# Will this change to a Trainium2 kernel pass its check?

The kernel runs 3 model parts in a row (aimv2, helium, llama1b) on the 8 cores of one Trainium2 chip. It is written with Tile and Bass and kept as a source tree under src/, which a build step joins into one file. The check builds it, runs it in the instruction-level simulator with the race detector on, and compares the outputs with a reference. The source before the change passes.

## The change

~~~diff
--- a/src/aimv2/outproj.py
+++ b/src/aimv2/outproj.py
@@ -3,21 +3,18 @@
 from src.common.columns import column
 from src.common.dims import ACT, F32, P
 from src.common.exchange import SPREAD
-from src.common.pipeline import Job
+from src.common.matmul import accumulate
 from src.common.message import send_squares
 from src.common.transpose import copy_out
 def project(kit, t):
     arena = kit.arena
     mix, w, msg = arena("a.mix_all", t), arena("a.w_o"), arena("a.x1_msg", t)
     bank = arena.bank(OUT, [P, P], F32)
-    pairs = [(arena("a.xr")[:, t, :], kit.const.eye[:])]
-    job = Job(bank, bank[:], pairs + [(w[:, k, :], mix[:, k, :]) for k in range(KD)])
-    sq, x1, scalar = arena("a.sq", t), arena("a.x1", t), kit.nc.scalar
-    job.to("act", lambda: scalar.activation(msg[:], bank[:], ACT.Copy, scale=column(kit, "aimv2_g_m")), msg, arena("g.columns1"))
-    job.to("act", lambda: scalar.activation(sq[:], bank[:], ACT.Square), sq)
-    job.to("dve", lambda: copy_out(kit, x1[:], bank[:], "dve"), x1)
-    kit.pipelines.run("project", [job])
+    accumulate(kit, bank[:], [(arena("a.xr")[:, t, :], kit.const.eye[:])] + [(w[:, k, :], mix[:, k, :]) for k in range(KD)])
+    kit.nc.scalar.activation(msg[:], bank[:], ACT.Copy, scale=column(kit, "aimv2_g_m"))
     kit.exchange.send(arena("a.x1_all", t)[:], msg[:], SPREAD)
+    kit.nc.scalar.activation(arena("a.sq", t)[:], bank[:], ACT.Square)
+    copy_out(kit, arena("a.x1", t)[:], bank[:], "dve")
 def sums(kit, t):
     send_squares(kit, kit.arena("a.sq", t), kit.arena("a.sums", t), kit.arena("a.x1_sums", t), SUMS)
 
--- a/src/aimv2/plan.py
+++ b/src/aimv2/plan.py
@@ -65,10 +65,10 @@
     Buffer("f.hid", (KH, LEAD), BF16, "f.activate", "f.down"),
     Buffer("f.y", (KD, LEAD), BF16, "f.sum_y", "l.gather"),
 ]
-IN, QK, V = (0, 1, 2, 5), (3, 4), (5, 2)
-SCORE, PT, MIX = (6, 7), (0, 1), (5, 2)
+IN, QK, V = (0, 1, 2, 5), (3, 4, 6, 7), (0, 1)
+SCORE, PT, MIX = (2, 5), (6, 7), (3, 4)
 OUT, SUMS = (0,), (1,)
 GATE, UP, HIDT, DOWN = (3, 4), (5,), (1,), (0, 1)
 FOLD, ROWS = (1,), (6, 7)
-F_PARTS, F_SUM, F_ROOT, F_GATE, F_UP, F_DOWN = (3, 4), (6,), (7,), (3,), (4,), (6, 7)
+F_PARTS, F_SUM, F_ROOT, F_GATE, F_UP, F_DOWN = (0, 1), (6,), (7,), (3,), (4,), (6, 7)
 
--- a/src/common/columns.py
+++ b/src/common/columns.py
@@ -12,7 +12,7 @@
 BUFFERS += [Buffer(f"g.{name}.bf16", (m, 8), BF16, START, "g.turn") for name, m in SPREAD_GAINS.items()]
 BUFFERS += [Buffer(f"g.{name}", (m, 8), F32, "g.turn", END) for name, m in SPREAD_GAINS.items()]
 def load(kit, group):
-    rows, at, queue = kit.arena(f"g.rows{group}"), 0, kit.nc.sync
+    rows, at, queue = kit.arena(f"g.rows{group}"), 0, kit.nc.sync if group else kit.nc.gpsimd
     for name, n in GROUPS[group]:
         values = kit.ins[name]
         if len(values.shape) == 1:
--- a/src/common/exchange.py
+++ b/src/common/exchange.py
@@ -25,25 +25,26 @@
         self.completions += self.tc.nc.gpsimd.remote_dma_broadcast_local_sem_inc
     def send_home(self, dst, src, apart=False):
         slots = [self.free.pop(0) for _ in range(CORES)] if apart else [self.free.pop(0)] * CORES
-        each = HOME_ENGINES.bit_count()
+        each = HOME_ENGINES.bit_count() * len(src)
         for arm in self.tc.SwitchCoreId([mybir.EngineType.Pool], n=NODE):
             rank = arm.logical % CORES
             home = get_cc_xor_peer_info(arm.logical, rank)
-            self.cc.remote_dma(
-                dst[rank],
-                src,
-                remote_sem=slots[rank],
-                pid=home.peer_pid,
-                routing_id=home.peer_routing_id,
-                dma_engine_mask=HOME_ENGINES,
-                local_sem=self.done,
-            )
+            for to, piece in zip(dst[rank], src):
+                self.cc.remote_dma(
+                    to,
+                    piece,
+                    remote_sem=slots[rank],
+                    pid=home.peer_pid,
+                    routing_id=home.peer_routing_id,
+                    dma_engine_mask=HOME_ENGINES,
+                    local_sem=self.done,
+                )
             if rank == 0 and apart:
-                for one, part in zip(slots, dst):
-                    self.cc.wait_inc(one, each, acquire=[part])
+                for one, parts in zip(slots, dst):
+                    self.cc.wait_inc(one, each, acquire=parts)
             elif rank == 0:
-                self.cc.wait_inc(slots[0], CORES * each, acquire=dst)
-        self.sources.append(src)
+                self.cc.wait_inc(slots[0], CORES * each, acquire=[part for parts in dst for part in parts])
+        self.sources += src
         self.completions += each
     def finish(self):
         self.cc.wait_inc(self.done, self.completions, acquire_for_writing=self.sources, block_collective=True)
--- a/src/common/stream.py
+++ b/src/common/stream.py
@@ -1,5 +1,5 @@
 from src.common.order import wait_for
-RING = 12
+RING = 4
 class Stream:
     def __init__(self, kit, lists):
         self.kit, self.issued = kit, 0
--- a/src/helium/outproj.py
+++ b/src/helium/outproj.py
@@ -1,7 +1,7 @@
 from src.common.dims import CORES, F32, P
 from src.common.pipeline import Job
 from src.common.transpose import copy_out
-from src.helium.config import HEADS, KO, Y, source
+from src.helium.config import HEADS, KO, source
 from src.helium.plan import OUT
 def project(kit, i):
     arena = kit.arena
@@ -13,10 +13,8 @@
     job = Job(bank, bank[:], pairs).to("act", lambda: copy_out(kit, y[:], bank[:], "act"), y)
     kit.pipelines.run("project", [job])
 def send(kit, i):
-    slots = [kit.arena("h.y_all", i)[:, r] for r in range(CORES)]
-    kit.exchange.send_home(slots, kit.arena("h.y", i)[:])
+    every, mine = kit.arena("h.y_all", i), kit.arena("h.y", i)
+    kit.exchange.send_home([[every[:, m, r, :] for m in range(2)] for r in range(CORES)], [mine[:, m, :] for m in range(2)])
 def write(kit, i):
-    for m in range(2):
-        rows = kit.outs[1][i * P : (i + 1) * P, m * Y : (m + 1) * Y].rearrange("p (r c) -> p r c", c=P)
-        kit.nc.sync.dma_start(rows, kit.arena("h.y_all", i)[:, :, m, :])
+    kit.nc.sync.dma_start(kit.outs[1][i * P : (i + 1) * P, :], kit.arena("h.y_all", i)[:].rearrange("p m r c -> p (m r c)"))
 
--- a/src/helium/plan.py
+++ b/src/helium/plan.py
@@ -5,7 +5,7 @@
 from src.helium.config import E, FEW, HEADS, KD, KO, QKV, TILES, Y
 RECEIVED = [
     Buffer("h.mix_all", (CORES, HEADS, P), BF16, START, "h.project", TILES),
-    Buffer("h.y_all", (CORES, 2, P), BF16, START, END, TILES),
+    Buffer("h.y_all", (2, CORES, P), BF16, START, END, TILES),
 ]
 AT_HOME = ("h.y_all",)
 BUFFERS = RECEIVED + [
--- a/src/llama1b/outproj.py
+++ b/src/llama1b/outproj.py
@@ -11,8 +11,8 @@
         for k in range(SLOTS):
             accumulate(kit, bank[:, m * SLOTS + k, :], [(arena("l.w_o", g * 2 + m)[:, k::SLOTS], mixT[:, g, :]) for g in range(2)])
     copy_out(kit, part[:], bank[:], "dve")
-    slots = [arena("l.part_all")[:, r, :] for r in range(CORES)]
-    kit.exchange.send_home(slots, part[:].rearrange("p c t -> p (c t)"), apart=True)
+    slots = [[arena("l.part_all")[:, r, :]] for r in range(CORES)]
+    kit.exchange.send_home(slots, [part[:].rearrange("p c t -> p (c t)")], apart=True)
 def add_up(kit):
     arena = kit.arena
     parts, x, yT, y = arena("l.part_all"), arena("l.x"), arena("l.yT"), arena("l.y")
--- a/src/order.py
+++ b/src/order.py
@@ -1,42 +1,31 @@
 ORDER = [
-    ("consts.first",), ("load", 4, False), ("columns", 0), ("load", 3, False), ("core",), ("load", 1, False),
-    ("columns", 1), ("load", 4, False), ("zero", 0), ("zero", 1), ("zero", 2), ("zero", 3), ("open",), ("warm", 9, 7),
-    ("g.turn", 0), ("a.squares", 0), ("a.squares", 1), ("a.squares", 2), ("a.squares", 3), ("warm", 2, 7),
-    ("a.root", 0), ("a.scale", 0), ("a.root", 1), ("a.scale", 1), ("a.turn", 0, 0, "dve"), ("a.root", 2),
-    ("a.scale", 2), ("a.turn", 0, 1, "dve"), ("warm", 2, 7), ("a.turn", 1, 1, "act"), ("a.root", 3), ("a.scale", 3),
-    ("a.turn", 1, 0, "dve"), ("a.residual",), ("warm", 1, 7), ("a.turn", 2, 1, "act"), ("a.turn", 2, 0, "dve"),
-    ("a.query_key", 1, 0, "act"), ("a.turn", 3, 1, "act"), ("a.turn", 3, 0, "dve"), ("a.query_key", 1, 1, "act"),
-    ("a.query_key", 0, 1, "act"), ("a.query_key", 1, 2, "act"), ("a.query_key", 1, 3, "act"),
-    ("a.values", 0, "act"), ("f.scores",), ("a.values", 1, "dve"), ("a.values", 2, "dve"), ("a.values", 3, "dve"),
-    ("f.turn_p",), ("a.query_key", 0, 2, "act"), ("f.mix",), ("a.scores", 1), ("f.project",), ("a.query_key", 0, 3, "act"),
-    ("load", 4), ("a.norm", 1), ("a.turn_p", 1, "dve"), ("a.scores", 2), ("a.mix", 1), ("a.query_key", 0, 0, "act"),
-    ("load", 3), ("a.norm", 2), ("a.turn_p", 2, "dve"), ("a.scores", 3), ("a.mix", 2), ("g.turn", 1), ("load", 2),
-    ("a.norm", 3), ("a.turn_p", 3, "act"), ("a.scores", 0), ("a.mix", 3), ("consts.rest",), ("load", 2), ("a.norm", 0),
-    ("a.turn_p", 0, "dve"), ("a.mix", 0), ("h.diagonals",), ("warm", 4, 0), ("load", 2),
-    ("f.sum_x1", 1), ("f.root",), ("f.gate",), ("f.scale",), ("f.up",), ("a.project", 1), ("f.activate",), ("f.down",),
-    ("a.sums_x1", 1), ("load", 2), ("a.project", 2), ("a.sums_x1", 2), ("h.fold", 0, "act"), ("a.project", 3),
-    ("a.sums_x1", 3), ("load", 2), ("h.fold", 1, "dve"), ("h.fold", 2, "act"), ("a.project", 0), ("a.sums_x1", 0),
-    ("load", 2), ("h.fold", 3, "dve"), ("h.fold", 4, "act"), ("h.fold", 5, "dve"), ("h.fold", 6, "act"), ("h.fold", 7, "dve"),
-    ("h.first.tables",),
-    ("a.root_x1", 1), ("f.sum_y",), ("h.first.query_key",), ("h.first.values",), ("h.first.root",), ("h.first.swap",),
-    ("a.gate", 1), ("h.first.scale",), ("h.first.rotate",), ("h.first.attend",), ("a.up", 1), ("a.activate", 1),
-    ("h.first.mix",), ("a.root_x1", 2), ("h.first.project",), ("a.finish", 1), ("load", 2), ("a.gate", 2), ("a.turn_hid", 1),
-    ("a.activate", 2), ("a.down", 1), ("a.up", 2), ("load", 2), ("a.finish", 2), ("a.root_x1", 3), ("a.gate", 3), ("a.turn_hid", 2),
-    ("a.activate", 3), ("a.down", 2), ("a.up", 3), ("load", 2), ("a.finish", 3), ("l.turn_keys", 0, "dve"), ("l.turn_keys", 1, "act"),
-    ("a.turn_hid", 3), ("a.down", 3), ("load", 2),
-    ("l.gather",), ("l.root",), ("l.multiply",), ("l.turn_keys", 2, "act"), ("l.scale",), ("l.turn_keys", 3, "dve"),
-    ("l.turn_keys", 4, "act"), ("a.fold", 1), ("a.sums_y", 1), ("l.turn_keys", 5, "dve"), ("l.rotate",), ("l.turn_keys", 6, "act"),
-    ("l.turn_keys", 7, "dve"), ("l.spread",), ("load", 3), ("a.fold", 2), ("a.sums_y", 2), ("l.score",), ("l.softmax",), ("load", 3),
-    ("a.root_x1", 0), ("a.gate", 0), ("a.fold", 3), ("a.sums_y", 3), ("a.activate", 0), ("load", 2),
-    ("l.turn",), ("l.own",), ("a.up", 0), ("a.finish", 0), ("h.root", 0), ("h.multiply", 0), ("l.mix",), ("load", 2), ("h.rotate", 0), ("a.turn_hid", 0),
-    ("l.project",), ("a.down", 0),
-    ("h.root", 1), ("h.multiply", 1), ("h.turn", 0), ("h.scores", 0, 0), ("h.scores", 0, 1), ("h.rotate", 1), ("h.norm", 0, 0),
-    ("h.norm", 0, 1), ("h.turn_p", 0, 0, "act"), ("h.turn_p", 0, 1, "dve"), ("h.root", 2), ("h.multiply", 2), ("h.turn", 1),
-    ("h.mix", 0), ("h.send_mix", 0), ("h.scores", 1, 0), ("h.scores", 1, 1), ("h.rotate", 2), ("h.norm", 1, 0), ("h.norm", 1, 1),
-    ("h.turn_p", 1, 0, "act"), ("h.turn_p", 1, 1, "dve"), ("h.turn", 2), ("h.mix", 1), ("h.send_mix", 1), ("h.scores", 2, 0),
-    ("h.scores", 2, 1), ("h.norm", 2, 0), ("h.norm", 2, 1), ("h.turn_p", 2, 0, "act"), ("h.turn_p", 2, 1, "dve"), ("h.mix", 2),
-    ("h.send_mix", 2), ("a.fold", 0), ("a.rows", 1, "act"), ("l.add_up",), ("h.project", 0), ("h.send", 0), ("a.rows", 2, "act"),
-    ("h.project", 1), ("h.send", 1), ("a.rows", 3, "act"), ("h.write", 0), ("h.project", 2), ("h.send", 2), ("a.rows", 0, "act"),
-    ("h.write", 1), ("h.write", 2),
+    ("consts.first",), ("columns", 0), ("load", 7, False), ("core",), ("load", 1, False), ("columns", 1), ("load", 4, False),
+    ("zero", 0, "act"), ("zero", 1, "dve"), ("zero", 2, "dve"), ("zero", 3, "dve"), ("open",), ("warm", 10, 7),
+    ("a.squares", 0), ("a.squares", 1), ("a.squares", 2), ("a.squares", 3), ("a.root", 0), ("g.turn", 0), ("warm", 2, 7),
+    ("a.scale", 0), ("a.root", 1), ("a.turn", 0, 0, "dve"), ("a.scale", 1), ("warm", 2, 7), ("a.root", 2), ("a.turn", 0, 1, "dve"),
+    ("a.scale", 2), ("a.turn", 1, 1, "act"), ("a.root", 3), ("a.turn", 1, 0, "dve"), ("a.residual",), ("warm", 1, 7),
+    ("a.scale", 3), ("a.query_key", 1, 0, "dve"), ("a.turn", 2, 1, "act"), ("a.turn", 2, 0, "dve"), ("a.query_key", 1, 1, "dve"),
+    ("a.turn", 3, 1, "act"), ("a.turn", 3, 0, "dve"), ("a.values", 0, "dve"), ("a.values", 1, "dve"), ("a.query_key", 1, 2, "dve"),
+    ("a.query_key", 0, 1, "act"), ("a.query_key", 1, 3, "act"), ("a.values", 2, "dve"),
+    ("f.scores",), ("a.values", 3, "dve"), ("a.scores", 1), ("a.query_key", 0, 2, "act"), ("f.turn_p",), ("f.mix",), ("a.scores", 2),
+    ("a.query_key", 0, 3, "act"), ("f.project",), ("a.norm", 1), ("load", 4), ("a.turn_p", 1, "dve"), ("a.query_key", 0, 0, "act"),
+    ("a.scores", 3), ("a.mix", 1), ("a.norm", 2), ("load", 2), ("a.turn_p", 2, "dve"), ("a.scores", 0), ("a.mix", 2), ("a.norm", 3), ("load", 2),
+    ("a.turn_p", 3, "act"), ("a.norm", 0), ("g.turn", 1), ("a.mix", 3), ("a.turn_p", 0, "dve"), ("load", 2), ("a.mix", 0), ("consts.rest",),
+    ("h.diagonals",), ("load", 3),
+    ("a.project", 1), ("f.sum_x1", 1), ("h.fold", 0, "act"), ("f.root",), ("a.sums_x1", 1), ("a.project", 2), ("f.gate",), ("f.scale",), ("f.up",), ("load", 2),
+    ("a.sums_x1", 2), ("h.fold", 1, "act"), ("f.activate",), ("a.project", 3), ("h.fold", 2, "dve"), ("f.down",), ("a.sums_x1", 3), ("load", 2),
+    ("a.project", 0), ("a.sums_x1", 0), ("h.fold", 3, "dve"), ("h.fold", 4, "act"), ("load", 2),
+    ("a.root_x1", 1), ("a.gate", 1), ("a.up", 1), ("a.activate", 1), ("h.fold", 5, "act"), ("h.fold", 6, "dve"), ("a.finish", 1), ("h.fold", 7, "act"), ("h.first.tables",), ("a.root_x1", 2), ("a.gate", 2),
+    ("a.turn_hid", 1), ("a.activate", 2), ("f.sum_y",), ("a.down", 1), ("h.first.query_key",), ("a.up", 2), ("a.finish", 2), ("h.first.root",), ("h.first.swap",), ("h.first.values",), ("load", 2),
+    ("a.root_x1", 3), ("a.gate", 3), ("h.first.scale",), ("h.first.rotate",), ("a.turn_hid", 2), ("a.activate", 3), ("h.first.attend",), ("a.down", 2), ("a.up", 3), ("h.first.mix",), ("load", 2),
+    ("a.finish", 3), ("h.first.project",), ("l.turn_keys", 0, "dve"), ("a.turn_hid", 3), ("l.turn_keys", 1, "act"), ("load", 2), ("a.down", 3), ("a.fold", 1),
+    ("l.turn_keys", 2, "act"), ("l.turn_keys", 3, "dve"), ("a.sums_y", 1), ("load", 3), ("a.root_x1", 0), ("a.gate", 0), ("a.fold", 2), ("a.activate", 0), ("a.up", 0), ("a.sums_y", 2), ("a.finish", 0),
+    ("l.turn_keys", 4, "act"), ("a.fold", 3), ("l.turn_keys", 5, "dve"), ("a.turn_hid", 0), ("a.sums_y", 3), ("a.down", 0), ("load", 3),
+    ("h.root", 0), ("h.multiply", 0), ("l.gather",), ("h.rotate", 0), ("l.turn_keys", 6, "act"), ("l.root",), ("l.multiply",), ("l.scale",), ("h.root", 1), ("h.multiply", 1), ("h.turn", 0), ("l.rotate",),
+    ("h.scores", 0, 0), ("h.scores", 0, 1), ("l.turn_keys", 7, "act"), ("l.spread",), ("h.norm", 0, 0), ("h.norm", 0, 1), ("h.rotate", 1), ("l.score",), ("h.turn_p", 0, 0, "act"), ("h.turn_p", 0, 1, "act"), ("load", 3),
+    ("l.softmax",), ("h.root", 2), ("h.multiply", 2), ("h.mix", 0), ("h.send_mix", 0), ("h.turn", 1), ("h.scores", 1, 0), ("h.scores", 1, 1), ("l.turn",), ("l.own",), ("h.norm", 1, 0), ("h.norm", 1, 1), ("l.mix",), ("h.turn_p", 1, 0, "act"), ("h.turn_p", 1, 1, "dve"), ("load", 3),
+    ("l.project",), ("h.rotate", 2), ("h.mix", 1), ("h.send_mix", 1), ("a.fold", 0), ("a.rows", 1, "act"), ("h.turn", 2), ("h.scores", 2, 0), ("h.scores", 2, 1), ("a.rows", 2, "act"), ("h.norm", 2, 0), ("h.norm", 2, 1),
+    ("h.turn_p", 2, 0, "act"), ("h.turn_p", 2, 1, "dve"), ("h.project", 0), ("h.send", 0), ("h.mix", 2), ("h.send_mix", 2), ("a.rows", 3, "act"), ("l.add_up",), ("h.project", 1), ("h.send", 1), ("a.rows", 0, "act"), ("h.write", 0),
+    ("h.project", 2), ("h.send", 2), ("h.write", 1), ("h.write", 2),
 ]
 
--- a/src/received.py
+++ b/src/received.py
@@ -1,12 +1,17 @@
 from src.aimv2.plan import RECEIVED as AIMV2
 from src.common.dims import CORES
 from src.common.exchange import open_exchange
+from src.common.transpose import copy_out
+from src.common.warm import N
 from src.helium import plan as helium
 from src.llama1b import plan as llama1b
 RECEIVED = AIMV2 + helium.RECEIVED + llama1b.RECEIVED
 AT_HOME = [(b.name, i) for b in RECEIVED if b.name in helium.AT_HOME + llama1b.AT_HOME for i in range(b.count)]
-def zero(kit, which):
-    kit.nc.vector.memset(kit.arena(*AT_HOME[which])[:], 0.0)
+def zero(kit, which, engine):
+    tile = kit.arena(*AT_HOME[which])[:]
+    flat = tile.rearrange("p r m c -> p (r m c)") if len(tile.shape) == 4 else tile.rearrange("p r c -> p (r c)")
+    parts = flat.rearrange("p (r n) -> p r n", n=N)
+    copy_out(kit, parts, kit.const.nothing[:].unsqueeze(1).to_broadcast(list(parts.shape)), engine)
 def open_all(kit):
     tiles = [t for b in RECEIVED for t in kit.arena.all_of(b.name)]
     kit.exchange = kit.stack.enter_context(open_exchange(kit.tc, tiles, len(tiles) + CORES))
~~~

## Review

The diff changes the PSUM bank tuples in src/aimv2/plan.py, among them QK, V, SCORE, PT and MIX. Which buffers and lifetimes does the plan list, and which banks do OUT, SUMS, GATE, UP, HIDT and DOWN name around the hunk?

~~~text
$ cat -n src/aimv2/plan.py | sed -n '1,76p'
1	from src.aimv2.config import HC, KD, KH, LEAD, T, TILES
2	from src.common.arena import END, START, Buffer
3	from src.chunks import loads
4	from src.common.dims import BF16, CORES, F32, P
5	from src.common.parts import COLUMNS
6	RECEIVED = [
7	    Buffer("a.mix_all", (KD, P), BF16, START, "a.project", TILES),
8	    Buffer("a.x1_all", (KD, P), BF16, START, "a.gate a.up", TILES),
9	    Buffer("a.x1_sums", (2 * P,), BF16, START, "a.root_x1", TILES, rows=CORES),
10	    Buffer("a.part_all", (CORES, P), BF16, START, "a.fold", TILES),
11	    Buffer("a.y_all", (KD, P), BF16, START, END, TILES),
12	    Buffer("a.y_sums", (2 * P,), BF16, START, END, TILES, rows=CORES),
13	    Buffer("f.parts", (CORES, COLUMNS), BF16, START, "f.sum_x1 f.sum_y l.gather", 3, shared=True),
14	]
15	BUFFERS = RECEIVED + [
16	    Buffer("a.x", (KD * P,), BF16, START, "a.scale f.sum_x1", TILES),
17	    Buffer("a.xr", (TILES, P), BF16, START, "a.project"),
18	    Buffer("a.stats", (2,), F32, "a.squares", "a.scale", TILES),
19	    Buffer("a.xn", (KD * P,), BF16, "a.squares", "a.turn", TILES),
20	    Buffer("a.hT", (KD, P), BF16, "a.turn", "a.query_key a.values", TILES, shared=True),
21	    Buffer("a.w_qkv", (KD, P), BF16, START, "a.query_key a.values", 3, shared=True),
22	    Buffer("a.w_o", (KD, P), BF16, START, "a.project"),
23	    Buffer("a.w_g", (KD // 2, HC), BF16, START, "a.gate", 2, shared=True),
24	    Buffer("a.w_u", (KD // 2, HC), BF16, START, "a.up", 2, shared=True),
25	    Buffer("a.w_d", (KD * P,), BF16, START, "a.down", KH, shared=True),
26	    Buffer("a.qT", (T,), BF16, "a.query_key", "a.scores"),
27	    Buffer("a.kT", (T,), BF16, "a.query_key", "a.scores"),
28	    Buffer("a.v", (TILES, P), BF16, "a.values", "a.mix"),
29	    Buffer("a.soft", (4,), F32, "a.scores", "a.norm", TILES),
30	    Buffer("a.p", (T,), BF16, "a.scores", "a.turn_p", TILES),
31	    Buffer("a.pT", (TILES, P), BF16, "a.turn_p", "a.mix", TILES),
32	    Buffer("a.mix", (P,), BF16, "a.mix", END, TILES),
33	    Buffer("a.x1", (P,), F32, "a.project", "a.fold", TILES),
34	    Buffer("a.x1_msg", (P,), BF16, "a.project", END, TILES),
35	    Buffer("a.sq", (P,), BF16, "a.project", "a.sums_x1", TILES),
36	    Buffer("a.sums", (2 * P,), BF16, "a.sums_x1", END, TILES, rows=1),
37	    Buffer("a.sq_y", (P,), BF16, "a.fold", "a.sums_y a.fold", TILES, shared=True),
38	    Buffer("a.sums2", (2 * P,), BF16, "a.sums_y", END, TILES, rows=1, shared=True),
39	    Buffer("a.rms", (3,), F32, "a.root_x1", "a.finish", TILES),
40	    Buffer("a.tanh", (HC,), F32, "a.activate", "a.activate", TILES),
41	    Buffer("a.gate", (HC,), F32, "a.activate", "a.finish", TILES),
42	    Buffer("a.hid", (HC,), BF16, "a.finish", "a.turn_hid", TILES),
43	    Buffer("a.hidT", (KH, P), BF16, "a.turn_hid", "a.down", TILES),
44	    Buffer("a.part", (CORES, P), BF16, "a.down", END, TILES),
45	    Buffer("a.y_msg", (P,), BF16, "a.fold", END, TILES),
46	    Buffer("a.y_rows", (KD * P,), BF16, "a.rows", END, TILES),
47	]
48	BUFFERS += [
49	    Buffer("f.w_o", (KD * P,), BF16, START, "f.project"),
50	    Buffer("f.soft", (4,), F32, "f.scores", "f.scores", rows=LEAD),
51	    Buffer("f.p", (T,), BF16, "f.scores", "f.turn_p", rows=LEAD),
52	    Buffer("f.pT", (TILES, LEAD), BF16, "f.turn_p", "f.mix"),
53	    Buffer("f.inv", (LEAD,), F32, "f.mix", "f.mix"),
54	    Buffer("f.mix", (LEAD,), BF16, "f.mix", "f.project"),
55	    Buffer("f.msg", (COLUMNS,), BF16, "f.project f.down h.first.project", END, 3, shared=True),
56	    Buffer("f.sq", (KD, LEAD), BF16, "f.sum_x1", "h.first.root"),
57	    Buffer("f.xg", (KD, LEAD), BF16, "f.sum_x1", "f.up f.gate"),
58	    Buffer("f.x1", (KD * LEAD,), F32, "f.sum_x1", "f.sum_y"),
59	    Buffer("f.rms", (2,), F32, "f.root", "h.first.scale", rows=LEAD),
60	    Buffer("f.diagonal", (2 * LEAD,), F32, "f.scale", "h.first.scale", rows=LEAD),
61	    Buffer("f.scale", (2 * LEAD,), F32, "f.scale", "h.first.rotate"),
62	    Buffer("f.g", (KH, LEAD), F32, "f.activate", "f.activate"),
63	    Buffer("f.u", (KH, LEAD), F32, "f.activate", "f.activate"),
64	    Buffer("f.tanh", (KH, LEAD), F32, "f.activate", "f.activate"),
65	    Buffer("f.hid", (KH, LEAD), BF16, "f.activate", "f.down"),
66	    Buffer("f.y", (KD, LEAD), BF16, "f.sum_y", "l.gather"),
67	]
68	IN, QK, V = (0, 1, 2, 5), (3, 4), (5, 2)
69	SCORE, PT, MIX = (6, 7), (0, 1), (5, 2)
70	OUT, SUMS = (0,), (1,)
71	GATE, UP, HIDT, DOWN = (3, 4), (5,), (1,), (0, 1)
72	FOLD, ROWS = (1,), (6, 7)
73	F_PARTS, F_SUM, F_ROOT, F_GATE, F_UP, F_DOWN = (3, 4), (6,), (7,), (3,), (4,), (6, 7)
~~~

The plan shows OUT in bank 0, SUMS and HIDT in bank 1, GATE in 3 and 4, UP in 5, and DOWN in 0 and 1. Those lines do not show how a tuple is turned into a bank. Which lines over src/ take a bank or name a function that does, and where do bank contents stay live between ORDER steps?

~~~text
$ grep -rnE 'bank\(|banks|\(GATE|\(UP' src
src/aimv2/first.py:11:    bank = arena.bank(SCORE, [LEAD, T], F32)
src/aimv2/first.py:16:    bank = kit.arena.bank(PT, [P, TILES, LEAD], BF16)
src/aimv2/first.py:22:    bank = arena.bank(MIX, [P, 2, LEAD], F32)
src/aimv2/first.py:32:    x, bank = arena("a.x", t), arena.bank(F_SUM, [P, KD * LEAD], F32)
src/aimv2/first.py:42:    bank, last = arena.bank(ring, [P, KH, LEAD], F32), rows_of(KH - 1)
src/aimv2/first.py:71:    bank, y = arena.bank(F_SUM, [P, KD * LEAD], F32), arena("f.y")[:].rearrange("p k t -> p (k t)")
src/aimv2/output.py:8:    bank = arena.bank(ROWS, [P, KD, P], BF16)
src/aimv2/norm_in.py:17:    bank, mine = kit.arena.bank(IN, [P, n, P], BF16), range(half * n, half * n + n)
src/aimv2/fold.py:9:    bank = arena.bank(FOLD, [P, P], F32)
src/aimv2/outproj.py:12:    bank = arena.bank(OUT, [P, P], F32)
src/aimv2/ffn.py:14:    x, n, bank = arena("a.x1_all", t), KD // 2, arena.bank(ring, [P, HC], F32)
src/aimv2/ffn.py:34:    bank = kit.arena.bank(HIDT, [P, KH, P], BF16)
src/aimv2/ffn.py:45:        bank, out = arena.bank(DOWN, [P, D // 2], F32), part[:, half * 4 : half * 4 + 4, :]
src/aimv2/attend.py:10:    bank = arena.bank(SCORE, [P, T], F32)
src/aimv2/attend.py:17:    bank = kit.arena.bank(PT, [P, TILES, P], BF16)
src/aimv2/attend.py:23:    bank = arena.bank(MIX, [P, P], F32)
src/aimv2/qkv.py:9:    w, hT, bank = arena("a.w_qkv", which), arena("a.hT", t), arena.bank(QK, [P, P], F32)
src/aimv2/qkv.py:14:    w, hT, bank = arena("a.w_qkv", VALUE), arena("a.hT", t), arena.bank(V, [P, P], F32)
src/common/parts.py:10:        bank = arena.bank(ring, [P, half, width], F32)
src/common/norm.py:15:    bank = kit.arena.bank(ring, list(out.shape), F32)
src/common/norm.py:22:    bank = kit.arena.bank(ring, [P, n], F32)
src/common/warm.py:6:    nothing, bank = kit.arena("c.nothing"), kit.arena.bank((bank,), [P, N], F32)
src/common/message.py:6:    bank = kit.arena.bank(ring, [1, P], F32)
src/common/message.py:13:    bank = kit.arena.bank(ring, [P, 1], F32)
src/common/arena.py:61:        self.psum = stack.enter_context(tc.tile_pool(name="banks", bufs=1, space=PSUM))
src/common/arena.py:74:    def bank(self, ring, shape, dtype):
src/common/columns.py:31:    bank = kit.arena.bank(ring, [P, n], BF16)
src/llama1b/mix.py:7:    p, bank = kit.arena("l.p"), kit.arena.bank(PT, [P, KEYS, ROWS], BF16)
src/llama1b/mix.py:12:    bank = arena.bank(NEW, [E, ROWS], F32)
src/llama1b/mix.py:19:    out, both = arena.bank(MIX, [P, B, 2, HEADS], F32), arena("l.halves")
src/llama1b/outproj.py:9:    bank = arena.bank(OUT, [P, KD, B], F32)
src/llama1b/outproj.py:19:    bank = arena.bank(SUM, [P, 2, SLOTS, B], F32)
src/llama1b/outproj.py:25:        rows = arena.bank(Y, [B, SLOTS, P], BF16)
src/llama1b/cache.py:7:    bank = arena.bank(CACHE, [P, KEYS, P], BF16)
src/llama1b/scores.py:8:    bank = arena.bank(SPREAD, [P, HEADS + 1, B], F32)
src/llama1b/scores.py:21:    old, new = arena.bank(SCORE, [ROWS, PAST], F32), arena.bank(NEW, [ROWS, 1], F32)
src/llama1b/qkv.py:14:    bank, y = arena.bank(X, [P, COLUMNS], F32), arena("f.y")[:, :, EVERY]
src/llama1b/qkv.py:29:    bank = kit.notes["l.qkv"] = arena.bank(QKV, [P, PARTS, B], F32)
src/llama1b/qkv.py:42:    bank = arena.bank(TURN, [P, PARTS, B], F32)
src/helium/first.py:15:    bank = arena.bank(F_TABLES, [P, 2, QUERIES + LEAD], F32)
(52 lines in all)
~~~

The list points to src/common/arena.py:74 as the function bank, with one PSUM pool at line 61; 52 lines matched and 40 were shown. How does arena choose a bank from a ring, and how does it place and release SBUF buffers when ORDER moves their first and last steps?

~~~text
$ cat -n src/common/arena.py | sed -n '1,80p'
1	from typing import NamedTuple
2	from src.common.dims import BANK, P, PSUM, SIZE
3	LIMIT = 190 * 1024
4	START, END = "start", "end"
5	class Buffer(NamedTuple):
6	    name: str
7	    shape: tuple
8	    dtype: object
9	    born: str
10	    dies: str
11	    count: int = 1
12	    rows: int = P
13	    shared: bool = False
14	    @property
15	    def bytes(self):
16	        n = SIZE[self.dtype]
17	        for d in self.shape:
18	            n *= d
19	        return -(-n // 32) * 32
20	    def life(self, index, order):
21	        def places(steps):
22	            if steps in (START, END):
23	                return [-1 if steps == START else len(order)]
24	            if steps.startswith("load:"):
25	                return loading(*map(int, steps.split(":")[1:]), order)
26	            every = self.count == 1 or self.shared
27	            mine = [i for i, s in enumerate(order) if s[0] in steps.split() and (every or s[1] == index)]
28	            assert mine, f"{self.name}: no step {steps} {index}"
29	            return mine
30	        return min(places(self.born)), max(places(self.dies))
31	def loading(first, end, order):
32	    places, done = [], 0
33	    for i, step in enumerate(order):
34	        if step[0] == "load":
35	            if done < end and done + step[1] > first:
36	                places.append(i)
37	            done += step[1]
38	    return places
39	def lay_out(buffers, order):
40	    placed, offsets = [], {}
41	    todo = [(b, i, *b.life(i, order)) for b in buffers for i in range(b.count)]
42	    todo.sort(key=lambda x: (x[2] - x[3], -x[0].bytes))
43	    for b, i, lo, hi in todo:
44	        assert lo <= hi, (b.name, i)
45	        start = 0
46	        for s, e in sorted((s, e) for s, e, l, h in placed if l <= hi and lo <= h):
47	            if start + b.bytes <= s:
48	                break
49	            start = max(start, e)
50	        placed.append((start, start + b.bytes, lo, hi))
51	        offsets[b.name, i] = start
52	    return offsets, max(e for _, e, _, _ in placed)
53	class Arena:
54	    def __init__(self, tc, stack, buffers, order):
55	        names = [b.name for b in buffers]
56	        assert len(set(names)) == len(names), "two buffers share a name"
57	        self.buffers = {b.name: b for b in buffers}
58	        self.offsets, top = lay_out(buffers, order)
59	        assert top <= LIMIT, f"the plan needs {top} bytes of SBUF"
60	        self.sbuf = stack.enter_context(tc.tile_pool(name="arena", bufs=1))
61	        self.psum = stack.enter_context(tc.tile_pool(name="banks", bufs=1, space=PSUM))
62	        self.tiles, self.turn = {}, {}
63	    def __call__(self, name, index=0):
64	        if (name, index) not in self.tiles:
65	            b = self.buffers[name]
66	            assert index < b.count, (name, index)
67	            label = name.replace(".", "_") + f"_{index}"
68	            self.tiles[name, index] = self.sbuf.tile([b.rows, *b.shape], b.dtype, name=label, offset=self.offsets[name, index])
69	        return self.tiles[name, index]
70	    def all_of(self, name):
71	        return [self(name, i) for i in range(self.buffers[name].count)]
72	    def tile_of(self, view):
73	        return next(t for t in self.tiles.values() if t[:].tensor.name == view.tensor.name)
74	    def bank(self, ring, shape, dtype):
75	        turn = self.turn[ring] = self.turn.get(ring, -1) + 1
76	        index = ring[turn % len(ring)]
77	        return self.psum.tile(list(shape), dtype, name=f"bank{index}", offset=index * BANK)
~~~

The bank list points to src/aimv2/ffn.py:14, where the ring is an argument; src/common/arena.py:74 is the function bank. Which gate and up banks stay live from one ORDER step to a later one, and what does each step read?

~~~text
$ cat -n src/aimv2/ffn.py | sed -n '1,60p'
1	from functools import partial
2	from src.aimv2.config import D, EPS, HC, KD, KH, ROOT, rows_of
3	from src.aimv2.plan import DOWN, GATE, HIDT, SUMS, UP
4	from src.common.dims import ACT, ALU, BF16, F32, P, cols
5	from src.common.exchange import SCATTER
6	from src.common.matmul import accumulate
7	from src.common.pipeline import Job
8	from src.common.message import root_of_squares
9	from src.common.transpose import copy_out
10	def root(kit, t):
11	    root_of_squares(kit, kit.arena("a.rms", t)[:, 0:1], kit.arena("a.x1_sums", t), SUMS, D, EPS)
12	def multiply(kit, t, weight, ring):
13	    arena = kit.arena
14	    x, n, bank = arena("a.x1_all", t), KD // 2, arena.bank(ring, [P, HC], F32)
15	    accumulate(kit, bank[:], [(x[:, k, :], arena(weight, k // n)[:, k % n, :]) for k in range(KD)])
16	    return bank
17	def gate(kit, t):
18	    kit.notes["gate", t] = multiply(kit, t, "a.w_g", GATE)
19	def up(kit, t):
20	    kit.notes["up", t] = multiply(kit, t, "a.w_u", UP)
21	def activate(kit, t):
22	    arena, nc, rms = kit.arena, kit.nc, kit.arena("a.rms", t)
23	    half, square, g = rms[:, 1:2], rms[:, 2:3], kit.notes["gate", t]
24	    nc.vector.tensor_scalar(half, rms[:, 0:1], ROOT / 2, None, ALU.mult)
25	    nc.vector.tensor_scalar(square, half, half, 2.0, ALU.mult, ALU.mult)
26	    tanh, lin = arena("a.tanh", t), arena("a.gate", t)
27	    nc.scalar.activation(tanh[:], g[:], ACT.Tanh, scale=half)
28	    nc.vector.scalar_tensor_tensor(lin[:], tanh[:], 1.0, g[:], ALU.add, ALU.mult)
29	def finish(kit, t):
30	    square, u = kit.arena("a.rms", t)[:, 2:3], kit.notes["up", t]
31	    kit.nc.vector.scalar_tensor_tensor(kit.arena("a.hid", t)[:], kit.arena("a.gate", t)[:], square, u[:], ALU.mult, ALU.mult)
32	def turn_hid(kit, t):
33	    hid, hidT = kit.arena("a.hid", t), kit.arena("a.hidT", t)
34	    bank = kit.arena.bank(HIDT, [P, KH, P], BF16)
35	    for f in range(KH):
36	        n = rows_of(f)
37	        kit.nc.tensor.transpose(bank[:n, f, :], hid[:, f * P : f * P + n], kit.const.eye[:])
38	    full = HC // P
39	    copy_out(kit, hidT[:, :full, :], bank[:, :full, :], "dve")
40	    copy_out(kit, hidT[: rows_of(full), full, :], bank[: rows_of(full), full, :], "act")
41	def down(kit, t):
42	    arena, jobs = kit.arena, []
43	    hidT, part = arena("a.hidT", t), arena("a.part", t)
44	    for half, engine in enumerate(("dve", "act")):
45	        bank, out = arena.bank(DOWN, [P, D // 2], F32), part[:, half * 4 : half * 4 + 4, :]
46	        pairs = [(hidT[: rows_of(f), f, :], arena("a.w_d", f)[: rows_of(f), cols(half, D // 2)]) for f in range(KH)]
47	        full = bank[:].rearrange("p (r c) -> p r c", c=P)
48	        jobs.append(Job(bank, bank[:], pairs).to(engine, partial(copy_out, kit, out, full, engine), part))
49	    kit.pipelines.run("down", jobs)
50	    kit.exchange.send(arena("a.part_all", t)[:], part[:], SCATTER)
~~~

src/common/arena.py:74-77 advances one counter per ring tuple and places the tile at index times BANK in PSUM. src/aimv2/ffn.py:14-31 keeps the UP tile, bank 5, from a.up to a.finish, and GATE to a.activate. The new ORDER puts h.fold 5 and 6 between a.up 1 and a.finish 1, and h.first.scale and h.first.rotate between a.gate 3 and a.activate 3. Which banks does src/helium/plan.py, the file in the diff, give to those steps?

~~~text
$ cat -n src/helium/plan.py | sed -n '1,64p'
1	from src.chunks import loads
2	from src.common.arena import END, START, Buffer
3	from src.common.dims import BF16, CORES, F32, P
4	from src.aimv2.config import LEAD
5	from src.helium.config import E, FEW, HEADS, KD, KO, QKV, TILES, Y
6	RECEIVED = [
7	    Buffer("h.mix_all", (CORES, HEADS, P), BF16, START, "h.project", TILES),
8	    Buffer("h.y_all", (CORES, 2, P), BF16, START, END, TILES),
9	]
10	AT_HOME = ("h.y_all",)
11	BUFFERS = RECEIVED + [
12	    Buffer("h.q_raw", (2, KD // 4, HEADS * E), BF16, loads("h.projections"), "h.fold", 4, shared=True),
13	    Buffer("h.k_raw", (2, KD // 2, E), BF16, loads("h.projections"), "h.fold", 2, shared=True),
14	    Buffer("h.v_raw", (2, KD // 2, E), BF16, loads("h.projections"), "h.fold", 2, shared=True),
15	    Buffer("h.w", (KD, QKV), BF16, "h.fold", "h.multiply"),
16	    Buffer("h.diagonal", (2, KD, P), BF16, "h.diagonals", "h.fold"),
17	    Buffer("h.w_o", (KO // 4, 2, P), BF16, loads("h.output"), "h.project", 4, shared=True),
18	    Buffer("h.angles", (2, TILES, E // 2), BF16, START, "h.rotate"),
19	    Buffer("h.rms", (2,), F32, "h.root", "h.rotate", TILES),
20	    Buffer("h.turn", (2, E // 2), F32, "h.rotate", "h.rotate", TILES),
21	    Buffer("h.prod", (4, HEADS + 1, E // 2), F32, "h.rotate", "h.rotate", TILES),
22	    Buffer("h.qk", (HEADS + 1, E), BF16, "h.rotate", "h.turn", TILES),
23	    Buffer("h.qT", (HEADS, P), BF16, "h.turn", "h.scores", TILES),
24	    Buffer("h.kT", (TILES, P), BF16, "h.turn", "h.scores"),
25	    Buffer("h.v", (TILES, E), BF16, "h.rotate", "h.mix"),
26	    Buffer("h.soft", (HEADS, 4), F32, "h.scores", "h.norm", TILES),
27	    Buffer("h.p", (HEADS, TILES * P), BF16, "h.scores", "h.turn_p", TILES),
28	    Buffer("h.pT", (HEADS, TILES, P), BF16, "h.turn_p", "h.mix", TILES),
29	    Buffer("h.mix", (HEADS, P), BF16, "h.send_mix", END, TILES),
30	    Buffer("h.y", (2, P), BF16, "h.project", END, TILES),
31	]
32	BUFFERS += [
33	    Buffer("f.h_w_o", (2 * Y,), BF16, loads("h.first"), "h.first.project", HEADS, shared=True),
34	    Buffer("f.angles", (2, E), BF16, "h.first.tables", "h.first.tables", rows=LEAD),
35	    Buffer("f.tables", (2, HEADS * FEW + LEAD), F32, "h.first.tables", "h.first.swap"),
36	    Buffer("f.qk", (HEADS * FEW + LEAD,), BF16, "h.first.query_key", "h.first.swap"),
37	    Buffer("f.prod", (2, HEADS * FEW + LEAD), F32, "h.first.swap", "h.first.rotate"),
38	    Buffer("f.v", (E,), BF16, "h.first.scale", "h.first.mix", rows=LEAD),
39	    Buffer("f.rotated", (HEADS * FEW + LEAD,), BF16, "h.first.rotate", "h.first.attend"),
40	    Buffer("f.soft2", (4,), F32, "h.first.attend", "h.first.attend", rows=HEADS * FEW),
41	    Buffer("f.few", (LEAD,), BF16, "h.first.attend", "h.first.attend", rows=HEADS * FEW),
42	    Buffer("f.fewT", (HEADS * FEW,), BF16, "h.first.attend", "h.first.mix", rows=LEAD),
43	    Buffer("f.inv2", (HEADS * FEW,), F32, "h.first.mix", "h.first.mix"),
44	    Buffer("f.mix2", (HEADS * FEW,), BF16, "h.first.mix", "h.first.project"),
45	]
46	QKV_RING, TURN, SUMS = (3, 4), (5,), (1,)
47	SCORE, PT, MIX = (0, 1), (5, 2), (5,)
48	OUT, FOLD = (6, 7), (5, 2)
49	F_QK, F_V, F_ROOT, F_SWAP, F_SCALE, F_SCORE, F_MIX, F_PARTS, F_TABLES = (7,), (2,), (6,), (6,), (7,), (6,), (7,), (6, 2), (2,)
~~~

The PSUM tiles of src/aimv2/ffn.py must survive any bank that h.fold or h.first steps take between them, and helium/plan.py holds the rings. Which helium lines take a bank, and by which ring names, for fold, scale, rotate, mix and root?

~~~text
$ grep -rnE 'FOLD|bank\(|kit, F_|F_[A-Z]+|kit.notes' src/helium
src/helium/first.py:9:from src.helium.plan import F_MIX, F_PARTS, F_QK, F_ROOT, F_SCALE, F_SCORE, F_SWAP, F_TABLES, F_V
src/helium/first.py:15:    bank = arena.bank(F_TABLES, [P, 2, QUERIES + LEAD], F32)
src/helium/first.py:21:    bank = kit.notes["f.qk"] = arena.bank(F_QK, [P, QUERIES + LEAD], F32)
src/helium/first.py:28:    bank = kit.notes["f.v"] = arena.bank(F_V, [LEAD, E], F32)
src/helium/first.py:31:    root_of_slots(kit, kit.arena("f.rms")[:, 1:2], kit.arena("f.sq")[:], F_ROOT, Y, EPS)
src/helium/first.py:35:    bank = arena.bank(F_SWAP, [P, QUERIES + LEAD], F32)
src/helium/first.py:37:    nc.vector.tensor_tensor(prod[:, 0], kit.notes["f.qk"][:], tables[:, 0], ALU.mult)
src/helium/first.py:43:    everywhere(kit, arena("f.scale")[:], arena("f.diagonal")[:], F_SCALE, "act")
src/helium/first.py:44:    nc.vector.tensor_scalar(arena("f.v")[:], kit.notes["f.v"][:], rms, ROOT, ALU.mult, ALU.mult)
src/helium/first.py:50:    bank = arena.bank(F_SCORE, [QUERIES, LEAD], F32)
src/helium/first.py:59:    bank = arena.bank(F_MIX, [P, 2, QUERIES], F32)
src/helium/first.py:70:    send_parts(kit, 2, blocks, F_PARTS)
src/helium/plan.py:48:OUT, FOLD = (6, 7), (5, 2)
src/helium/plan.py:49:F_QK, F_V, F_ROOT, F_SWAP, F_SCALE, F_SCORE, F_MIX, F_PARTS, F_TABLES = (7,), (2,), (6,), (6,), (7,), (6,), (7,), (6, 2), (2,)
src/helium/fold.py:5:from src.helium.plan import FOLD
src/helium/fold.py:13:    diagonal, bank = kit.arena("h.diagonal"), kit.arena.bank(FOLD, [P, QKV], F32)
src/helium/outproj.py:9:    bank = arena.bank(OUT, [P, 2, P], F32)
src/helium/attend.py:10:    bank = arena.bank(SCORE, [P, n * P], F32)
src/helium/attend.py:18:    bank = kit.arena.bank(PT, [P, n, P], BF16)
src/helium/attend.py:23:    bank = kit.notes["mix", i] = arena.bank(MIX, [P, HEADS, P], F32)
src/helium/attend.py:28:    copy_out(kit, out[:], kit.notes["mix", i][:], "act")
src/helium/qkv.py:12:    bank = kit.notes["qkv", i] = kit.arena.bank(QKV_RING, [P, QKV], F32)
src/helium/qkv.py:16:    rms, turn, bank = arena("h.rms", i), arena("h.turn", i), kit.notes["qkv", i]
src/helium/qkv.py:28:    qk, out = arena("h.qk", i), arena.bank(TURN, [P, n, P], BF16)
~~~

In src/helium/plan.py:48 the FOLD ring is banks 5 and 2, so two consecutive fold tiles would cover both banks, including the 5 that a.up 1 holds until a.finish 1. The h.first.scale tile is bank 7 by line 49. Does each h.fold step take one bank, which engine writes it, and does it run in place or get delayed?

~~~text
$ cat -n src/helium/fold.py | sed -n '1,40p'
1	from src.common.dims import ALU, F32, P
2	from src.common.matmul import accumulate
3	from src.common.transpose import copy_out
4	from src.helium.config import E, HEADS, KD, QKV
5	from src.helium.plan import FOLD
6	PARTS = (("h.q_raw", 4, 0, HEADS * E), ("h.k_raw", 2, HEADS * E, E), ("h.v_raw", 2, HEADS * E + E, E))
7	def diagonals(kit):
8	    diagonal, g = kit.arena("h.diagonal"), kit.arena("g.helium_g_a")
9	    for m in range(2):
10	        for k in range(KD):
11	            kit.nc.vector.tensor_scalar(diagonal[:, m, k, :], kit.const.eye[:], g[:, m, k : k + 1], None, ALU.mult)
12	def fold_halves(kit, k, engine):
13	    diagonal, bank = kit.arena("h.diagonal"), kit.arena.bank(FOLD, [P, QKV], F32)
14	    for m in range(2):
15	        for name, pieces, at, n in PARTS:
16	            raw = kit.arena(name, k * pieces // KD)[:, m, k % (KD // pieces), :]
17	            accumulate(kit, bank[:, at : at + n], [(diagonal[:, m, k, :], raw)], first=m == 0 and at == 0, last=m == 1 and at + n == QKV)
18	    copy_out(kit, kit.arena("h.w")[:, k, :], bank[:], engine)
~~~

The tile call of src/common/arena.py:77 gives an explicit offset inside a pool. What do the library files say about a new tile on the memory of an older one, its release, and a later use of the older tile?

~~~text
$ grep -rnE '(released|overlap|offset.*tile|stale|deadlock|cycle)' lib/concourse
(library or docs, not printed)
~~~

src/helium/fold.py:13 takes one FOLD bank per step and lines 14-17 accumulate into it, so folds 5 and 6 cover banks 5 and 2 in some order while a.up 1 is unread in bank 5. The library search did not show what becomes of the older tile. What do the docs say about tiles with an explicit offset, release, and reading a tile whose memory a newer tile took?

~~~text
$ grep -rnE 'offset=|releas|[Dd]eadlock|stale|same memory|overlapp' docs
(library or docs, not printed)
~~~

src/common/arena.py:75 keys its counter by the ring's value, so rings of equal tuples share one turn. Which ring tuples and step names over src/ decide whether h.fold runs at its place in ORDER and in which bank folds 5 and 6 land?

~~~text
$ grep -rnE '\(5, 2\)|fold_halves|\(5,\)|tile_on|deadlock|notes = ' src
src/aimv2/plan.py:68:IN, QK, V = (0, 1, 2, 5), (3, 4), (5, 2)
src/aimv2/plan.py:69:SCORE, PT, MIX = (6, 7), (0, 1), (5, 2)
src/aimv2/plan.py:71:GATE, UP, HIDT, DOWN = (3, 4), (5,), (1,), (0, 1)
src/steps.py:94:    "h.fold": h_fold.fold_halves,
src/helium/plan.py:46:QKV_RING, TURN, SUMS = (3, 4), (5,), (1,)
src/helium/plan.py:47:SCORE, PT, MIX = (0, 1), (5, 2), (5,)
src/helium/plan.py:48:OUT, FOLD = (6, 7), (5, 2)
src/helium/fold.py:12:def fold_halves(kit, k, engine):
~~~

src/steps.py:94 maps h.fold to fold_halves, and the grep shows that only aimv2 V, MIX and helium PT, FOLD are tuples (5, 2); the change drops the aimv2 two, so folds 0 to 6 take 5, 2, 5, 2, 5, 2, 5 and fold 6 meets a.up 1. The docs grep pointed to the Tile offsets section of 02-tile.md at lines 48-66. What does it say happens when the older tile is read after the newer one is written?

~~~text
$ cat -n docs/trainium-docs/programming-models/02-tile.md | sed -n '46,68p'
(library or docs, not printed)
~~~

The grep named src/steps.py:94 for fold_halves. Does the build in that file run each ORDER step in turn, so that the fold 6 tile is written before a.finish 1, or does anything there postpone or group steps?

~~~text
$ cat -n src/steps.py | sed -n '60,139p'
60	    "a.sums_x1": a_out.sums,
61	    "a.root_x1": a_ffn.root,
62	    "a.gate": a_ffn.gate,
63	    "a.up": a_ffn.up,
64	    "a.activate": a_ffn.activate,
65	    "a.finish": a_ffn.finish,
66	    "a.turn_hid": a_ffn.turn_hid,
67	    "a.down": a_ffn.down,
68	    "a.fold": a_fold.fold,
69	    "a.sums_y": a_fold.sums,
70	    "a.rows": a_output.write,
71	    "f.scores": a_first.scores,
72	    "f.turn_p": a_first.turn_p,
73	    "f.mix": a_first.mix,
74	    "f.project": a_first.project,
75	    "f.sum_x1": a_first.sum_x1,
76	    "f.root": a_first.root,
77	    "f.gate": a_first.gate,
78	    "f.up": a_first.up,
79	    "f.scale": a_first.scale,
80	    "f.activate": a_first.activate,
81	    "f.down": a_first.down,
82	    "f.sum_y": a_first.sum_y,
83	    "h.first.tables": h_first.tables,
84	    "h.first.query_key": h_first.query_key,
85	    "h.first.values": h_first.values,
86	    "h.first.root": h_first.root,
87	    "h.first.swap": h_first.swap,
88	    "h.first.scale": h_first.scale,
89	    "h.first.rotate": h_first.rotate,
90	    "h.first.attend": h_first.attend,
91	    "h.first.mix": h_first.mix,
92	    "h.first.project": h_first.project,
93	    "h.diagonals": h_fold.diagonals,
94	    "h.fold": h_fold.fold_halves,
95	    "h.root": h_qkv.root,
96	    "h.multiply": h_qkv.multiply,
97	    "h.rotate": h_qkv.rotate_heads,
98	    "h.turn": h_qkv.turn,
99	    "h.scores": h_attend.scores,
100	    "h.norm": h_attend.norm,
101	    "h.turn_p": h_attend.turn_p,
102	    "h.mix": h_attend.mix,
103	    "h.send_mix": h_attend.send_mix,
104	    "h.project": h_out.project,
105	    "h.send": h_out.send,
106	    "h.write": h_out.write,
107	    "l.turn_keys": l_cache.turn_keys,
108	    "l.gather": l_qkv.gather,
109	    "l.root": l_qkv.root,
110	    "l.multiply": l_qkv.multiply,
111	    "l.scale": l_qkv.scale,
112	    "l.rotate": l_qkv.rotate,
113	    "l.spread": l_scores.spread,
114	    "l.score": l_scores.score,
115	    "l.softmax": l_scores.softmax,
116	    "l.turn": l_mix.turn,
117	    "l.own": l_mix.own_values,
118	    "l.mix": l_mix.values,
119	    "l.project": l_out.project,
120	    "l.add_up": l_out.add_up,
121	}
~~~

The Tile page showed, for tiles placed with offset=, that Tile holds back the first write to such a tile until the last use of every tile written before it on those bytes is over. src/steps.py:60-121 is a name table and did not show how steps are run; the schedule order itself was not read. Does the check stop on the cycle between h.fold 6 and a.finish 1 through bank 5?

## Verdict

1. The new ORDER puts h.fold 5 ("act") and h.fold 6 ("dve") between a.up 1 and a.finish 1; the old ORDER ran every fold before a.up 1.
2. a.up 1 writes UP, bank 5 (src/aimv2/plan.py:71, ffn.py:14); a.finish 1 reads it on the vector engine (ffn.py:31).
3. src/helium/plan.py:48 gives FOLD (5, 2), and arena.py:75 counts per tuple value. With aimv2 V and MIX moved off (5, 2), folds 0 to 6 take 5, 2, 5, 2, 5, 2, 5. Fold 6 takes bank 5.
4. By the Tile page, for tiles placed with offset=, Tile holds back the first write to a tile until the last use of every tile written before it on those bytes is over. The matmuls of fold 6 therefore wait for a.finish 1.
5. The copy of fold 6 (fold.py:18, "dve") waits for those matmuls and stands ahead of a.finish 1 on the same engine if ORDER is kept. The cycle is matmul, copy, a.finish, matmul: a deadlock. Fold 5 in bank 5 would not avoid it, since fold 6 follows it.
6. Other gate tiles: the h.first rings in plan.py:49 do not name banks 3 or 4, so a.gate 3 is clear of them.
7. Open, not read: whether the scheduler keeps ORDER, the send_home counts, the stream ring of 4, the zero copies, the gpsimd column loads, and the other bank rings. None is needed for the cycle, apart from the kept order, which is likely.

Forecast: deadlock.

## The check

~~~text
tile_stack_aimv2_helium_llama1b.py: 50 modules, 1534 lines
E   concourse.bass_interp.DeadlockException: Deadlock detected!
E   Tile bank5_1089 (needed by I-1090, InstMatmult from src/common/matmul.py:4) is waiting for a slot of tag 'offset=10240 bytes=2048 bufs=1 align_bytes=32' of pool 'banks' (bufs=1); all of that tag's slots are held by bank5_1066.
E   If the tiles on a line above must be live at the same time, raise bufs= for their tag or give some of them another tag.
E   If tiles on the same bytes must be live at the same time, give one of them other bytes, for example with offset= or a larger ring window.
Core 0 deadlocked waiting for tile slot bank5_1089 (space=PSUM, bytes=262144, tag=Some("offset=10240 bytes=2048 bufs=1 align_bytes=32_banks_98")) in I-1090
(cores stuck: [0]; every core's waits and its program are in check.log)
1 failed
~~~

## Finding the cause

The check stopped at the build on a bank 5 slot: bank5_1089 waits for bank5_1066, and that fits the forecast but does not name the steps. Which lines of check.log name these two tiles and the instructions that hold and wait?

~~~text
$ grep -rnE 'bank5_1089|bank5_1066|waiting|blocked' check.log
2:Core 0, ins I-1091, InstMatmult from src/common/matmul.py:4 deadlocked waiting for instruction I-1090, InstMatmult from src/common/matmul.py:4 to start in instruction I-1091
3:Core 0, ins I-1092, InstMatmult from src/common/matmul.py:4 deadlocked waiting for instruction I-1090, InstMatmult from src/common/matmul.py:4 to start in instruction I-1092
4:Core 0, ins I-1092, InstMatmult from src/common/matmul.py:4 deadlocked waiting for instruction I-1091, InstMatmult from src/common/matmul.py:4 to start in instruction I-1092
5:Core 0, ins I-1093, InstMatmult from src/common/matmul.py:4 deadlocked waiting for instruction I-1092, InstMatmult from src/common/matmul.py:4 to start in instruction I-1093
6:Core 0, ins I-1093, InstMatmult from src/common/matmul.py:4 deadlocked waiting for instruction I-1091, InstMatmult from src/common/matmul.py:4 to start in instruction I-1093
7:Core 0, ins I-1093, InstMatmult from src/common/matmul.py:4 deadlocked waiting for instruction I-1090, InstMatmult from src/common/matmul.py:4 to start in instruction I-1093
8:Core 0, ins I-1094, InstMatmult from src/common/matmul.py:4 deadlocked waiting for instruction I-1091, InstMatmult from src/common/matmul.py:4 to start in instruction I-1094
9:Core 0, ins I-1094, InstMatmult from src/common/matmul.py:4 deadlocked waiting for instruction I-1093, InstMatmult from src/common/matmul.py:4 to start in instruction I-1094
10:Core 0, ins I-1094, InstMatmult from src/common/matmul.py:4 deadlocked waiting for instruction I-1092, InstMatmult from src/common/matmul.py:4 to start in instruction I-1094
11:Core 0, ins I-1095, InstMatmult from src/common/matmul.py:4 deadlocked waiting for instruction I-1094, InstMatmult from src/common/matmul.py:4 to start in instruction I-1095
12:Core 0, ins I-1095, InstMatmult from src/common/matmul.py:4 deadlocked waiting for instruction I-1093, InstMatmult from src/common/matmul.py:4 to start in instruction I-1095
13:Core 0, ins I-1095, InstMatmult from src/common/matmul.py:4 deadlocked waiting for instruction I-1092, InstMatmult from src/common/matmul.py:4 to start in instruction I-1095
14:Core 0, ins I-1096, InstTensorCopy from src/common/transpose.py:8 deadlocked waiting for instruction I-1094, InstMatmult from src/common/matmul.py:4 to complete in instruction I-1096
15:Core 0, ins I-1096, InstTensorCopy from src/common/transpose.py:8 deadlocked waiting for instruction I-1093, InstMatmult from src/common/matmul.py:4 to complete in instruction I-1096
16:Core 0, ins I-1096, InstTensorCopy from src/common/transpose.py:8 deadlocked waiting for instruction I-1095, InstMatmult from src/common/matmul.py:4 to complete in instruction I-1096
17:Core 0, ins I-1098, InstTensorScalarPtr from src/aimv2/ffn.py:31 deadlocked waiting for instruction I-1096, InstTensorCopy from src/common/transpose.py:8 to start in instruction I-1098
[cut]
~~~

The message names a matmul from src/common/matmul.py:4 as the waiter on bank 5, without the step that asked for it. Which lines of check.log carry the source file of a step or an instruction that is stuck behind it?

~~~text
$ grep -rnE 'src/(helium|aimv2|llama1b)/|I-10[0-9][0-9]' check.log
2:Core 0, ins I-1091, InstMatmult from src/common/matmul.py:4 deadlocked waiting for instruction I-1090, InstMatmult from src/common/matmul.py:4 to start in instruction I-1091
3:Core 0, ins I-1092, InstMatmult from src/common/matmul.py:4 deadlocked waiting for instruction I-1090, InstMatmult from src/common/matmul.py:4 to start in instruction I-1092
4:Core 0, ins I-1092, InstMatmult from src/common/matmul.py:4 deadlocked waiting for instruction I-1091, InstMatmult from src/common/matmul.py:4 to start in instruction I-1092
5:Core 0, ins I-1093, InstMatmult from src/common/matmul.py:4 deadlocked waiting for instruction I-1092, InstMatmult from src/common/matmul.py:4 to start in instruction I-1093
6:Core 0, ins I-1093, InstMatmult from src/common/matmul.py:4 deadlocked waiting for instruction I-1091, InstMatmult from src/common/matmul.py:4 to start in instruction I-1093
7:Core 0, ins I-1093, InstMatmult from src/common/matmul.py:4 deadlocked waiting for instruction I-1090, InstMatmult from src/common/matmul.py:4 to start in instruction I-1093
8:Core 0, ins I-1094, InstMatmult from src/common/matmul.py:4 deadlocked waiting for instruction I-1091, InstMatmult from src/common/matmul.py:4 to start in instruction I-1094
9:Core 0, ins I-1094, InstMatmult from src/common/matmul.py:4 deadlocked waiting for instruction I-1093, InstMatmult from src/common/matmul.py:4 to start in instruction I-1094
10:Core 0, ins I-1094, InstMatmult from src/common/matmul.py:4 deadlocked waiting for instruction I-1092, InstMatmult from src/common/matmul.py:4 to start in instruction I-1094
11:Core 0, ins I-1095, InstMatmult from src/common/matmul.py:4 deadlocked waiting for instruction I-1094, InstMatmult from src/common/matmul.py:4 to start in instruction I-1095
12:Core 0, ins I-1095, InstMatmult from src/common/matmul.py:4 deadlocked waiting for instruction I-1093, InstMatmult from src/common/matmul.py:4 to start in instruction I-1095
13:Core 0, ins I-1095, InstMatmult from src/common/matmul.py:4 deadlocked waiting for instruction I-1092, InstMatmult from src/common/matmul.py:4 to start in instruction I-1095
14:Core 0, ins I-1096, InstTensorCopy from src/common/transpose.py:8 deadlocked waiting for instruction I-1094, InstMatmult from src/common/matmul.py:4 to complete in instruction I-1096
15:Core 0, ins I-1096, InstTensorCopy from src/common/transpose.py:8 deadlocked waiting for instruction I-1093, InstMatmult from src/common/matmul.py:4 to complete in instruction I-1096
16:Core 0, ins I-1096, InstTensorCopy from src/common/transpose.py:8 deadlocked waiting for instruction I-1095, InstMatmult from src/common/matmul.py:4 to complete in instruction I-1096
17:Core 0, ins I-1098, InstTensorScalarPtr from src/aimv2/ffn.py:31 deadlocked waiting for instruction I-1096, InstTensorCopy from src/common/transpose.py:8 to start in instruction I-1098
[cut]
~~~

Lines 2-17 of check.log show all but the closing wait of the cycle: the vector copy I-1096 waits for matmuls I-1093 to I-1095, those wait behind I-1090, and I-1098 from src/aimv2/ffn.py:31 waits for I-1096 to start. Does the build pass once a.finish 1 stands before h.fold 5 and h.fold 6?

The build's message names bank5_1089, written by matmul I-1090, waiting for the slot that bank5_1066 holds. bank5_1066 is likely the UP tile of a.up 1 (src/aimv2/ffn.py:14, UP in bank 5), whose last reader is a.finish 1 (ffn.py:31, I-1098). I-1090 is likely the first matmul of h.fold 6, since FOLD (5, 2) gives its seventh tile bank 5. The copy I-1096 of that fold (src/helium/fold.py:18, "dve") waits for the fold's matmuls, and I-1098 waits for I-1096 to start, because ORDER puts it later on the vector engine. The cycle is I-1090, I-1098, I-1096, I-1090. The line of the new src/order.py that places h.fold 5 and h.fold 6 between a.up 1 and a.finish 1 set it off.

~~~diff
--- a/src/order.py
+++ b/src/order.py
@@ -15,7 +15,7 @@
     ("a.project", 1), ("f.sum_x1", 1), ("h.fold", 0, "act"), ("f.root",), ("a.sums_x1", 1), ("a.project", 2), ("f.gate",), ("f.scale",), ("f.up",), ("load", 2),
     ("a.sums_x1", 2), ("h.fold", 1, "act"), ("f.activate",), ("a.project", 3), ("h.fold", 2, "dve"), ("f.down",), ("a.sums_x1", 3), ("load", 2),
     ("a.project", 0), ("a.sums_x1", 0), ("h.fold", 3, "dve"), ("h.fold", 4, "act"), ("load", 2),
-    ("a.root_x1", 1), ("a.gate", 1), ("a.up", 1), ("a.activate", 1), ("h.fold", 5, "act"), ("h.fold", 6, "dve"), ("a.finish", 1), ("h.fold", 7, "act"), ("h.first.tables",), ("a.root_x1", 2), ("a.gate", 2),
+    ("a.root_x1", 1), ("a.gate", 1), ("a.up", 1), ("a.activate", 1), ("a.finish", 1), ("h.fold", 5, "act"), ("h.fold", 6, "dve"), ("h.fold", 7, "act"), ("h.first.tables",), ("a.root_x1", 2), ("a.gate", 2),
     ("a.turn_hid", 1), ("a.activate", 2), ("f.sum_y",), ("a.down", 1), ("h.first.query_key",), ("a.up", 2), ("a.finish", 2), ("h.first.root",), ("h.first.swap",), ("h.first.values",), ("load", 2),
     ("a.root_x1", 3), ("a.gate", 3), ("h.first.scale",), ("h.first.rotate",), ("a.turn_hid", 2), ("a.activate", 3), ("h.first.attend",), ("a.down", 2), ("a.up", 3), ("h.first.mix",), ("load", 2),
     ("a.finish", 3), ("h.first.project",), ("l.turn_keys", 0, "dve"), ("a.turn_hid", 3), ("l.turn_keys", 1, "act"), ("load", 2), ("a.down", 3), ("a.fold", 1),
~~~

The cycle on bank 5 between h.fold 6 and a.finish 1 goes away, because the vector engine reads the UP tile before the copy of fold 6. The kernel likely builds and passes; the home sends, the ring of 4 and the later bank reuse were not read and remain the open risk.

~~~text
tile_stack_aimv2_helium_llama1b.py: 50 modules, 1534 lines
E   concourse.bass_interp.DeadlockException: Deadlock detected!
E   Tile bank2_1885 (needed by I-1886, InstMatmult from src/common/transpose.py:4) is waiting for a slot of tag 'offset=4096 bytes=2048 bufs=1 align_bytes=32' of pool 'banks' (bufs=1); all of that tag's slots are held by bank2_1864.
E   If the tiles on a line above must be live at the same time, raise bufs= for their tag or give some of them another tag.
E   If tiles on the same bytes must be live at the same time, give one of them other bytes, for example with offset= or a larger ring window.
Core 0 deadlocked waiting for tile slot bank2_1885 (space=PSUM, bytes=262144, tag=Some("offset=4096 bytes=2048 bufs=1 align_bytes=32_banks_98")) in I-1886
(cores stuck: [0]; every core's waits and its program are in check.log)
1 failed
~~~

The build now stops later: bank2_1885, wanted by a transpose, waits for bank2_1864, so the bank 5 cycle is gone and a second one on bank 2 shows. Which rings in src/ name bank 2, and with the aimv2, helium and llama1b plans, which tile could be bank2_1864?

~~~text
$ grep -rnE '^[A-Z_0-9, ]+ = .*\([0-9, ]+\)' src
src/aimv2/plan.py:68:IN, QK, V = (0, 1, 2, 5), (3, 4, 6, 7), (0, 1)
src/aimv2/plan.py:69:SCORE, PT, MIX = (2, 5), (6, 7), (3, 4)
src/aimv2/plan.py:70:OUT, SUMS = (0,), (1,)
src/aimv2/plan.py:71:GATE, UP, HIDT, DOWN = (3, 4), (5,), (1,), (0, 1)
src/aimv2/plan.py:72:FOLD, ROWS = (1,), (6, 7)
src/aimv2/plan.py:73:F_PARTS, F_SUM, F_ROOT, F_GATE, F_UP, F_DOWN = (0, 1), (6,), (7,), (3,), (4,), (6, 7)
src/llama1b/plan.py:39:CACHE = (0, 5)
src/llama1b/plan.py:40:X, ROOT_RING, QKV, TURN, SPREAD = (7,), (6,), (2,), (7,), (6,)
src/llama1b/plan.py:41:SCORE, NEW, PT, MIX = (7,), (2,), (6,), (7,)
src/llama1b/plan.py:42:OUT, SUM, Y = (6,), (4,), (6, 7)
src/llama1b/qkv.py:10:PLACES = [(m, k) for m in range(2) for k in range(SLOTS)]
src/helium/config.py:8:FEW, EVERY = 16, slice(1, 32, 2)
src/helium/plan.py:46:QKV_RING, TURN, SUMS = (3, 4), (5,), (1,)
src/helium/plan.py:47:SCORE, PT, MIX = (0, 1), (5, 2), (5,)
src/helium/plan.py:48:OUT, FOLD = (6, 7), (5, 2)
src/helium/plan.py:49:F_QK, F_V, F_ROOT, F_SWAP, F_SCALE, F_SCORE, F_MIX, F_PARTS, F_TABLES = (7,), (2,), (6,), (6,), (7,), (6,), (7,), (6, 2), (2,)
~~~

The message gives I-1886 as the waiting transpose, and a holder numbered 1864. Which lines of check.log name instructions from I-1860 to I-1919 with step files, so that the readers that cannot start are known?

~~~text
$ grep -rnE 'ins I-1(8[6-9]|9[01])[0-9], [A-Za-z]+ from src/[a-z0-9]+/[a-z_]+.py:[0-9]+ deadlocked waiting for (instruction I-1(8[6-9]|9[01])[0-9], Inst(TensorScalarPtr|TensorCopy|TensorTensor|Activation|TensorReduce|Reciprocal)|tile)' check.log
34:Core 0, ins I-1910, InstActivation from src/llama1b/scores.py:32 deadlocked waiting for instruction I-1887, InstTensorCopy from src/common/transpose.py:7 to start in instruction I-1910
35:Core 0, ins I-1911, InstActivation from src/llama1b/scores.py:33 deadlocked waiting for instruction I-1910, InstActivation from src/llama1b/scores.py:32 to start in instruction I-1911
36:Core 0, ins I-1912, InstTensorTensor from src/llama1b/scores.py:34 deadlocked waiting for instruction I-1910, InstActivation from src/llama1b/scores.py:32 to complete in instruction I-1912
37:Core 0, ins I-1912, InstTensorTensor from src/llama1b/scores.py:34 deadlocked waiting for instruction I-1911, InstActivation from src/llama1b/scores.py:33 to complete in instruction I-1912
38:Core 0, ins I-1913, InstReciprocal from src/llama1b/scores.py:35 deadlocked waiting for instruction I-1912, InstTensorTensor from src/llama1b/scores.py:34 to complete in instruction I-1913
39:Core 0, ins I-1914, InstTensorScalarPtr from src/llama1b/scores.py:36 deadlocked waiting for instruction I-1913, InstReciprocal from src/llama1b/scores.py:35 to complete in instruction I-1914
40:Core 0, ins I-1914, InstTensorScalarPtr from src/llama1b/scores.py:36 deadlocked waiting for instruction I-1911, InstActivation from src/llama1b/scores.py:33 to complete in instruction I-1914
41:Core 0, ins I-1915, InstTensorScalarPtr from src/llama1b/scores.py:37 deadlocked waiting for instruction I-1913, InstReciprocal from src/llama1b/scores.py:35 to complete in instruction I-1915
42:Core 0, ins I-1915, InstTensorScalarPtr from src/llama1b/scores.py:37 deadlocked waiting for instruction I-1910, InstActivation from src/llama1b/scores.py:32 to complete in instruction I-1915
43:Core 0, ins I-1915, InstTensorScalarPtr from src/llama1b/scores.py:37 deadlocked waiting for instruction I-1914, InstTensorScalarPtr from src/llama1b/scores.py:36 to start in instruction I-1915
~~~

The rings show bank 2 in llama1b NEW (plan.py:41) and in helium PT (plan.py:47), and check.log line 34 has the activation of src/llama1b/scores.py:32 waiting behind I-1887, a copy of src/common/transpose.py:7. From which step to which step does the NEW tile of scores.py:21 stay in use?

~~~text
$ cat -n src/llama1b/scores.py | sed -n '1,40p'
1	from src.common.dims import ACT, ALU, AXIS, F32, P
2	from src.common.matmul import accumulate
3	from src.llama1b.config import B, HEADS, PAIRS, PARTS, PAST, ROWS, SCALE
4	from src.llama1b.plan import NEW, SCORE, SPREAD
5	def spread(kit):
6	    arena, nc = kit.arena, kit.nc
7	    qk, q, k = arena("l.qk"), arena("l.q_pairs"), arena("l.k_pairs")
8	    bank = arena.bank(SPREAD, [P, HEADS + 1, B], F32)
9	    for h in range(HEADS):
10	        accumulate(kit, bank[:, h, :], [((kit.const.upper if h % 2 else kit.const.lower)[:], qk[:, h // 2, :])])
11	    accumulate(kit, bank[:, HEADS, :], [(kit.const.upper[:], qk[:, PARTS - 1, :])])
12	    whole = [P, PAIRS, B, HEADS]
13	    heads = bank[:, :HEADS, :].rearrange("p h b -> p b h").unsqueeze(1).to_broadcast(whole)
14	    nc.vector.tensor_tensor(q[:], heads, kit.const.pairs[:].unsqueeze(3).to_broadcast(whole), ALU.mult)
15	    nc.scalar.copy(k[:64], bank[:64, HEADS, 0::2])
16	    nc.scalar.copy(k[64:], bank[64:, HEADS, 1::2])
17	def score(kit):
18	    arena = kit.arena
19	    q, k, kT = arena("l.q_pairs"), arena("l.k_pairs"), arena("l.kT")
20	    rows = [q[:, j].rearrange("p b h -> p (b h)") for j in range(PAIRS)]
21	    old, new = arena.bank(SCORE, [ROWS, PAST], F32), arena.bank(NEW, [ROWS, 1], F32)
22	    accumulate(kit, old[:], [(rows[j], kT[:, j, :]) for j in range(PAIRS)])
23	    accumulate(kit, new[:], [(rows[j], k[:, j : j + 1]) for j in range(PAIRS)])
24	    kit.notes["scores"] = old, new
25	def softmax(kit):
26	    arena, nc, (old, new) = kit.arena, kit.nc, kit.notes["scores"]
27	    p, p_new, soft = arena("l.p"), arena("l.p_new"), arena("l.soft")
28	    top, shift, total, own, both, inv = (soft[:, i : i + 1] for i in range(6))
29	    nc.vector.reduce_max(top, old[:], AXIS.X)
30	    nc.vector.tensor_tensor(top, top, new[:], ALU.max)
31	    nc.vector.tensor_scalar(shift, top, -SCALE, None, ALU.mult)
32	    nc.scalar.activation(own, new[:], ACT.Exp, bias=shift, scale=SCALE)
33	    nc.scalar.activation(p[:], old[:], ACT.Exp, bias=shift, scale=SCALE, accum_out=total)
34	    nc.vector.tensor_tensor(both, total, own, ALU.add)
35	    nc.vector.reciprocal(inv, both)
36	    nc.vector.tensor_scalar(p[:], p[:], inv, None, ALU.mult)
37	    nc.vector.tensor_scalar(p_new[:], own, inv, None, ALU.mult)
~~~

ORDER places h.turn_p 0 0 and h.turn_p 0 1 between l.score and l.softmax, and helium PT is (5, 2). Does each h.turn_p step take one PT bank, and which tiles do the neighbouring helium steps hold?

~~~text
$ cat -n src/helium/attend.py | sed -n '1,35p'
1	from src.common.dims import BF16, F32, P, cols
2	from src.common.exchange import GATHER
3	from src.common.matmul import accumulate
4	from src.common.softmax import exponents, normalise
5	from src.common.transpose import copy_out, flip
6	from src.helium.config import HEADS, SCALE
7	from src.helium.plan import MIX, PT, SCORE
8	def scores(kit, i, h):
9	    arena, n = kit.arena, i + 1
10	    bank = arena.bank(SCORE, [P, n * P], F32)
11	    accumulate(kit, bank[:], [(arena("h.qT", i)[:, h, :], arena("h.kT")[:, :n, :])], last=False)
12	    accumulate(kit, bank[:, cols(i)], [(kit.const.eye[:], kit.const.causal[:])], first=False)
13	    exponents(kit, arena("h.p", i)[:, h, : n * P], bank[:], SCALE, arena("h.soft", i)[:, h, :])
14	def norm(kit, i, h):
15	    normalise(kit, kit.arena("h.p", i)[:, h, : (i + 1) * P], kit.arena("h.soft", i)[:, h, :])
16	def turn_p(kit, i, h, engine):
17	    n, p = i + 1, kit.arena("h.p", i)
18	    bank = kit.arena.bank(PT, [P, n, P], BF16)
19	    flip(kit, bank, [p[:, h, cols(j)] for j in range(n)])
20	    copy_out(kit, kit.arena("h.pT", i)[:, h, :n, :], bank[:], engine)
21	def mix(kit, i):
22	    arena, v, pT = kit.arena, kit.arena("h.v"), kit.arena("h.pT", i)
23	    bank = kit.notes["mix", i] = arena.bank(MIX, [P, HEADS, P], F32)
24	    for h in range(HEADS):
25	        accumulate(kit, bank[:, h, :], [(v[:, j, :], pT[:, h, j, :]) for j in range(i + 1)])
26	def send_mix(kit, i):
27	    arena, out = kit.arena, kit.arena("h.mix", i)
28	    copy_out(kit, out[:], kit.notes["mix", i][:], "act")
29	    kit.exchange.send(arena("h.mix_all", i)[:].rearrange("p r h t -> p r (h t)"), out[:].rearrange("p h t -> p (h t)"), GATHER)
~~~

The QKV ring of src/llama1b/plan.py:40 is bank 2 as well, and src/llama1b/qkv.py:29 keeps its tile in kit.notes. Which steps read the l.qkv tile, and do they all precede l.score in ORDER?

~~~text
$ cat -n src/llama1b/qkv.py | sed -n '12,70p'
12	    arena, nc = kit.arena, kit.nc
13	    x, sq, xg, g = arena("l.x"), arena("l.sq"), arena("l.xg"), arena("g.llama1b_g_a")
14	    bank, y = arena.bank(X, [P, COLUMNS], F32), arena("f.y")[:, :, EVERY]
15	    halves = bank[:].rearrange("p (m k t) -> p m k t", m=2, t=B)
16	    add_parts(kit, 2, bank, [(halves[:, m], kit.const.eye[:], y) for m in range(2)])
17	    copy_out(kit, x[:], halves, "dve")
18	    nc.scalar.activation(sq[:], x[:], ACT.Square)
19	    for m in range(2):
20	        nc.vector.tensor_tensor(xg[:, m], x[:, m], g[:, m, :].unsqueeze(2).to_broadcast([P, SLOTS, B]), ALU.mult)
21	def root(kit):
22	    arena = kit.arena
23	    rms = arena("l.rms")
24	    root_of_slots(kit, rms[:], arena("l.sq")[:].rearrange("p m k t -> p (m k) t"), ROOT_RING, D, EPS)
25	    diagonal(kit, arena("l.diagonal")[:], rms[:], kit.const.eye[:B, :B], ROOT)
26	def multiply(kit):
27	    arena = kit.arena
28	    xg, v, key, n = arena("l.xg"), arena("l.w_v"), arena("l.w_k"), SLOTS // 4
29	    bank = kit.notes["l.qkv"] = arena.bank(QKV, [P, PARTS, B], F32)
30	    for c in range(PARTS - 1):
31	        accumulate(kit, bank[:, c, :], [(arena("l.w_q", k // n)[:, m, k % n, cols(c)], xg[:, m, k, :]) for m, k in PLACES])
32	    for rows, w in ((slice(0, E), v), (slice(E, P), key)):
33	        accumulate(kit, bank[rows, PARTS - 1, :], [(w[:, m, k, :], xg[:, m, k, :]) for m, k in PLACES])
34	def scale(kit):
35	    arena = kit.arena
36	    everywhere(kit, arena("l.scale")[:], arena("l.diagonal")[:], ROOT_RING, "act")
37	    scale = arena("l.scale")[:].unsqueeze(1).to_broadcast([P, PARTS, B])
38	    kit.nc.vector.tensor_tensor(arena("l.qkv")[:], kit.notes["l.qkv"][:], scale, ALU.mult)
39	def rotate(kit):
40	    arena, nc = kit.arena, kit.nc
41	    qkv, prod = arena("l.qkv"), arena("l.prod")
42	    bank = arena.bank(TURN, [P, PARTS, B], F32)
43	    accumulate(kit, bank[:], [(kit.const.turn64[:], qkv[:])])
44	    nc.vector.tensor_scalar(prod[:], bank[:], column(kit, "llama1b_sin"), None, ALU.mult)
45	    nc.vector.scalar_tensor_tensor(arena("l.qk")[:], qkv[:], column(kit, "llama1b_cos"), prod[:], ALU.mult, ALU.add)
~~~

src/llama1b/mix.py:12 takes NEW, bank 2, in l.own, and h.turn_p 1 steps follow l.own in ORDER. Is the l.own tile read inside its own step, and is the MIX tile of line 19 too?

~~~text
$ cat -n src/llama1b/mix.py | sed -n '1,36p'
1	from src.common.dims import ALU, BF16, F32, P, cols
2	from src.common.matmul import accumulate
3	from src.common.transpose import copy_out, flip
4	from src.llama1b.config import B, E, HEADS, KEYS, PARTS, ROWS
5	from src.llama1b.plan import MIX, NEW, PT
6	def turn(kit):
7	    p, bank = kit.arena("l.p"), kit.arena.bank(PT, [P, KEYS, ROWS], BF16)
8	    flip(kit, bank, [p[:, cols(j)] for j in range(KEYS)], rows=ROWS)
9	    copy_out(kit, kit.arena("l.pT")[:], bank[:], "dve")
10	def own_values(kit):
11	    arena = kit.arena
12	    bank = arena.bank(NEW, [E, ROWS], F32)
13	    accumulate(kit, bank[:], [(arena("l.p_new")[:].to_broadcast([ROWS, E]), kit.const.eye[:ROWS, :ROWS])])
14	    v = arena("l.qkv")[:E, PARTS - 1, :].unsqueeze(2).to_broadcast([E, B, HEADS])
15	    kit.nc.vector.tensor_tensor(arena("l.own")[:], v, bank[:].rearrange("p (b h) -> p b h", h=HEADS), ALU.mult)
16	def values(kit):
17	    arena = kit.arena
18	    pT, own, mixT = (arena(n) for n in ("l.pT", "l.own", "l.mixT"))
19	    out, both = arena.bank(MIX, [P, B, 2, HEADS], F32), arena("l.halves")
20	    for b in range(B):
21	        v = arena("l.v", b // 4)[:, b % 4].rearrange("p j e -> p (j e)")
22	        slots = [(cols(j), slice(2 * j, 2 * j + 2)) for j in range(KEYS // 2)]
23	        accumulate(kit, out[:, b], [(v[:, c], pT[:, s, b * HEADS : (b + 1) * HEADS]) for c, s in slots])
24	    kit.nc.vector.tensor_tensor(both[:], out[:E, :, 0], own[:], ALU.add)
25	    halves = lambda t: t.rearrange("p b (g two) -> p two g b", two=2)
26	    for half in range(2):
27	        kit.nc.vector.tensor_tensor(mixT[half * E : half * E + E], halves(out[E:, :, 1])[:, half], halves(both[:])[:, half], ALU.add)
~~~

The lines answer the span question: the NEW tile of llama1b/scores.py:21 lasts to lines 30 and 32 in l.softmax; l.qkv is last read from PSUM in l.scale, and l.own reads its bank inside its step. h.turn_p takes one PT bank each. Does the build pass with l.softmax before h.turn_p 0 1?

The message names bank2_1885, first written by the transpose I-1886, waiting for bank2_1864. The holder is likely the NEW tile of l.score (src/llama1b/scores.py:21, bank 2), read in l.softmax at lines 30 and 32. The new src/order.py puts h.turn_p 0 0 and h.turn_p 0 1 between these two steps. Each takes one PT tile (src/helium/attend.py:18) from the ring (5, 2), whose counter the eight folds share and leave even, so they take banks 5 and 2. The copy of h.turn_p 0 1 runs on the scalar engine ("act"), likely I-1887. Line 34 of check.log has I-1910 (scores.py:32) waiting for I-1887 to start. The cycle is transpose I-1886, softmax I-1910, copy I-1887, transpose I-1886. It is a second fault of the change, on another bank than the first.

~~~diff
--- a/src/order.py
+++ b/src/order.py
@@ -22,8 +22,8 @@
     ("l.turn_keys", 2, "act"), ("l.turn_keys", 3, "dve"), ("a.sums_y", 1), ("load", 3), ("a.root_x1", 0), ("a.gate", 0), ("a.fold", 2), ("a.activate", 0), ("a.up", 0), ("a.sums_y", 2), ("a.finish", 0),
     ("l.turn_keys", 4, "act"), ("a.fold", 3), ("l.turn_keys", 5, "dve"), ("a.turn_hid", 0), ("a.sums_y", 3), ("a.down", 0), ("load", 3),
     ("h.root", 0), ("h.multiply", 0), ("l.gather",), ("h.rotate", 0), ("l.turn_keys", 6, "act"), ("l.root",), ("l.multiply",), ("l.scale",), ("h.root", 1), ("h.multiply", 1), ("h.turn", 0), ("l.rotate",),
-    ("h.scores", 0, 0), ("h.scores", 0, 1), ("l.turn_keys", 7, "act"), ("l.spread",), ("h.norm", 0, 0), ("h.norm", 0, 1), ("h.rotate", 1), ("l.score",), ("h.turn_p", 0, 0, "act"), ("h.turn_p", 0, 1, "act"), ("load", 3),
-    ("l.softmax",), ("h.root", 2), ("h.multiply", 2), ("h.mix", 0), ("h.send_mix", 0), ("h.turn", 1), ("h.scores", 1, 0), ("h.scores", 1, 1), ("l.turn",), ("l.own",), ("h.norm", 1, 0), ("h.norm", 1, 1), ("l.mix",), ("h.turn_p", 1, 0, "act"), ("h.turn_p", 1, 1, "dve"), ("load", 3),
+    ("h.scores", 0, 0), ("h.scores", 0, 1), ("l.turn_keys", 7, "act"), ("l.spread",), ("h.norm", 0, 0), ("h.norm", 0, 1), ("h.rotate", 1), ("l.score",), ("h.turn_p", 0, 0, "act"), ("l.softmax",), ("h.turn_p", 0, 1, "act"), ("load", 3),
+    ("h.root", 2), ("h.multiply", 2), ("h.mix", 0), ("h.send_mix", 0), ("h.turn", 1), ("h.scores", 1, 0), ("h.scores", 1, 1), ("l.turn",), ("l.own",), ("h.norm", 1, 0), ("h.norm", 1, 1), ("l.mix",), ("h.turn_p", 1, 0, "act"), ("h.turn_p", 1, 1, "dve"), ("load", 3),
     ("l.project",), ("h.rotate", 2), ("h.mix", 1), ("h.send_mix", 1), ("a.fold", 0), ("a.rows", 1, "act"), ("h.turn", 2), ("h.scores", 2, 0), ("h.scores", 2, 1), ("a.rows", 2, "act"), ("h.norm", 2, 0), ("h.norm", 2, 1),
     ("h.turn_p", 2, 0, "act"), ("h.turn_p", 2, 1, "dve"), ("h.project", 0), ("h.send", 0), ("h.mix", 2), ("h.send_mix", 2), ("a.rows", 3, "act"), ("l.add_up",), ("h.project", 1), ("h.send", 1), ("a.rows", 0, "act"), ("h.write", 0),
     ("h.project", 2), ("h.send", 2), ("h.write", 1), ("h.write", 2),
~~~

The scalar engine reads the NEW tile in l.softmax before the copy of h.turn_p 0 1, so the bank 2 cycle goes away and the build likely completes. The run likely passes; the home sends and the stream ring were not read and stay open.

~~~text
tile_stack_aimv2_helium_llama1b.py: 50 modules, 1534 lines
Relative error of output 0 in the simulator: 3.845e-03
Relative error of output 1 in the simulator: 5.928e-03
Relative error of output 2 in the simulator: 7.166e-03
1 passed
~~~

The fix was run again with one part left out at a time (lines of the changed kernel):
- src/order.py:18: needed; without it: E   concourse.bass_interp.DeadlockException: Deadlock detected!
- src/order.py:25: needed; without it: E   concourse.bass_interp.DeadlockException: Deadlock detected!

## Why

The new src/order.py closes two cycles at the build. h.fold 6 takes bank 5 before a.finish 1 has read the UP tile, and its "dve" copy stands ahead of that read. h.turn_p 0 1 takes bank 2 before l.softmax has read the NEW tile, and its "act" copy stands ahead of scores.py:32. The messages do not name the steps; rings and ORDER point to them. With both moves the check passed; with either left out it deadlocked.

The first try called a pass likely with only bank 5 cured, but the NEW tile of src/llama1b/scores.py:21 is in use until l.softmax, past h.turn_p 0 1.

In these runs, reusing a bank and copying it out ahead of the older tile's last reader on the same engine deadlocked; with that reader first in both places, the build held.

Read before the verdict: src/aimv2/plan.py:1-76, src/common/arena.py:1-80, src/aimv2/ffn.py:1-60, src/helium/plan.py:1-64, src/helium/fold.py:1-40, docs/trainium-docs/programming-models/02-tile.md:46-68, src/steps.py:60-139.
